# Will this change to a Trainium2 kernel pass its check?

The kernel runs 3 model parts in a row (loftr, citri, dsdec) on the 8 cores of one Trainium2 chip. It is written with Tile and Bass and kept as a source tree under src/, which a build step joins into one file. The check builds it, runs it in the instruction-level simulator with the race detector on, and compares the outputs with a reference. The source before the change passes.

## The change

~~~diff
--- a/src/citri/ffn.py
+++ b/src/citri/ffn.py
@@ -42,7 +42,7 @@
         out = a.f32(4 + o % 4)[:, 0:128]
         if o >= 4:
             nc.tensor.wait_ge(k.act, n.act + o - 3)
-        product(k, out, ((block(a.wdown, i, o), a.hidp[:, i, :], (k.act, n.act - 7 + i)) for i in range(8))).then_inc(k.pe, 1)
+        product(k, out, ((block(a.wdown, i, o), a.hidp[:, i, :], *[(k.act, n.act - 7 + i)] * (o == 0)) for i in range(8))).then_inc(k.pe, 1)
         nc.scalar.wait_ge(k.pe, n.pe + o + 1)
         nc.scalar.copy(a.psend[:, o, :], out).then_inc(k.act, 1)
     return n._replace(pe=n.pe + 8, act=n.act + 8)
--- a/src/dsdec/ffn.py
+++ b/src/dsdec/ffn.py
@@ -28,7 +28,7 @@
         g = a.vc3[:, VEC["g_m"] + 8 * i:VEC["g_m"] + 8 * i + 8]
         nc.vector.wait_ge(k.dve, n.dve + i + 1)
         nc.vector.tensor_tensor(a.xg2[:, h, :], a.xn[:, h, :], spread(g, 2, 48), OP.mult).then_inc(k.dve, 1)
-    product(k, a.f32(5)[:, 0:48], ((a.ones11[:], a.xnq[:, b, :], (k.act, n.act + b // 8 + 1)) for b in range(16))).then_inc(k.pe, 1)
+    product(k, a.f32(5)[:, 0:48], ((a.ones11[:], a.xnq[:, b, :], *[(k.act, n.act + b // 8 + 1)] * (b % 8 == 0)) for b in range(16))).then_inc(k.pe, 1)
     nc.scalar.wait_ge(k.pe, n.pe + 1)
     nc.scalar.activation(out=a.r4[:], in_=a.f32(5)[:, 0:48], func=AF.Ln, bias=a.eps[:, 1:2]).then_inc(k.act, 1)
     nc.scalar.wait_ge(k.act, n.act + 3)
@@ -40,7 +40,7 @@
     for w, load, bank in ((a.wgate, WGATE, 2), (a.wupg, WUP, 3)):
         stream.wait(nc.tensor, k, load)
         for o in range(3):
-            ins = product(k, a.f32(bank)[:, o * 48:o * 48 + 48], ((block(w, i, o), a.xg2[:, i, :], (k.dve, n.dve - 1 + i // 8)) for i in range(16)))
+            ins = product(k, a.f32(bank)[:, o * 48:o * 48 + 48], ((block(w, i, o), a.xg2[:, i, :], *[(k.dve, n.dve - 1 + i // 8)] * (i % 8 == 0)) for i in range(16)))
         ins.then_inc(k.pe, 1)
     nc.vector.wait_ge(k.act, n.act)
     for i, (out, bank) in enumerate(((a.gt, 2), (a.ut, 3))):
--- a/src/dsdec/query.py
+++ b/src/dsdec/query.py
@@ -26,7 +26,7 @@
     stream.wait(nc.tensor, k, WQ)
     for out, at, m in ((q, 0, 128), (r, 128, 64)):
         for h in range(2):
-            ins = product(k, out[:, h * 48:h * 48 + 48], ((a.wq3[:, i, h * 192 + at:h * 192 + at + m], a.xg[:, i, :], (k.dve, n.dve - 1 + i // 8)) for i in range(16)))
+            ins = product(k, out[:, h * 48:h * 48 + 48], ((a.wq3[:, i, h * 192 + at:h * 192 + at + m], a.xg[:, i, :], *[(k.dve, n.dve - 1 + i // 8)] * (i % 8 == 0)) for i in range(16)))
         ins.then_inc(k.pe, 1)
     nc.tensor.wait_ge(k.small.latent, 16)
     product(k, kv, ((a.xg[:, i, :], a.wkv[:, i, :]) for i in range(16))).then_inc(k.pe, 1)
--- a/src/loftr/mlp.py
+++ b/src/loftr/mlp.py
@@ -32,7 +32,7 @@
         out = a.f32(1 + o % 4)
         if o >= 4:
             nc.tensor.wait_ge(k.act, n.act + o - 3)
-        product(k, out[:, 0:NP + 1], ((block(a.wmup, i, o), a.h2[:, i, :], (k.dve, n.dve - 3 + i)) for i in range(4))).then_inc(k.pe, 1)
+        product(k, out[:, 0:NP + 1], ((block(a.wmup, i, o), a.h2[:, i, :], *[(k.dve, n.dve - 3 + i)] * (o == 0)) for i in range(4))).then_inc(k.pe, 1)
         at = VEC["b_mup"] + o
         nc.vector.wait_ge(k.pe, n.pe + o + 1)
         nc.vector.tensor_tensor(a.gb1[:, o:o + 1], out[:, NP:NP + 1], a.vc1[:, at:at + 1], OP.add).then_inc(k.dve, 1)
@@ -46,7 +46,7 @@
     for o in range(4):
         at = (o % 2) * NP
         out = a.f32(5 + o // 2)[:, at:at + NP]
-        ins = product(k, out, ((block(a.wmdown, i, o), a.hid1[:, i, :], (k.act, n.act - 7 + i)) for i in range(8)), start=False, shared=True)
+        ins = product(k, out, ((block(a.wmdown, i, o), a.hid1[:, i, :], *[(k.act, n.act - 7 + i)] * (o == 0)) for i in range(8)), start=False, shared=True)
         if o % 2:
             ins.then_inc(k.pe, 1)
     nc.vector.wait_ge(k.pe, n.pe + 1)
~~~

## Review

The change makes some tensor-engine waits conditional inside calls of product in six places. First question: where is product defined, and which files call it?

~~~text
$ grep -rnE 'product\(|def product|def block|def spread' src
src/citri/gate.py:17:    product(k, out, ((a.wsq[:, i, :], a.ysb[:, i:i + 1]) for i in range(8))).then_inc(k.pe, 1)
src/citri/conv.py:29:        ins = product(k, out, ((a.diag[:, b, j, :], a.y0c[:, b % 4, FIRST + j:FIRST + j + CONV_N]) for j in range(TAPS)))
src/citri/ffn.py:28:        product(k, out[:, 0:width], ((block(a.wup, i, o), x[:, i, 0:width], *ready[i]) for i in range(8))).then_inc(k.pe, 1)
src/citri/ffn.py:45:        product(k, out, ((block(a.wdown, i, o), a.hidp[:, i, :], (k.act, n.act - 7 + i)) for i in range(8))).then_inc(k.pe, 1)
src/citri/ffn.py:53:        product(k, out, ((block(a.wdown, i, o), a.hid2[:, i, :]) for i in range(8))).then_inc(k.pe, 1)
src/common/gemm.py:1:def product(k, out, pieces, start=True, stop=True, shared=False):
src/common/gemm.py:8:def block(w, i, o, size=128):
src/common/ops.py:6:def spread(ap, dim, n):
src/common/norms.py:6:    product(k, out, ((ones, r) for r in rounded)).then_inc(k.pe, 1)
src/common/norms.py:22:    product(k, out, ((ones, s, (k.act, after)) for s, after in squares)).then_inc(k.pe, 1)
src/loftr/norm.py:26:def blocks(k, t, half):
src/loftr/query.py:13:            ins = product(k, out, [(block(a.brow, 2, b), a.e0[:])] + [(block(a.wq, i, b), a.hT[:, i, :]) for i in range(4)])
src/loftr/kv.py:11:        product(k, out, [(a.e0[:, 0:m], a.brow[:, i, :], (sem, 32))] + [(a.hT[:, b, first:first + m], w[:, b, :], ready[b]) for b in range(4)]).then_inc(k.pe, 1)
src/loftr/kv.py:42:            ins = product(k, out, ((a.kk[:m, t, g * 128:g * 128 + 128], a.vv[:m, t, g, :]) for t, (_, m) in enumerate(TILES)))
src/loftr/mlp.py:35:        product(k, out[:, 0:NP + 1], ((block(a.wmup, i, o), a.h2[:, i, :], (k.dve, n.dve - 3 + i)) for i in range(4))).then_inc(k.pe, 1)
src/loftr/mlp.py:49:        ins = product(k, out, ((block(a.wmdown, i, o), a.hid1[:, i, :], (k.act, n.act - 7 + i)) for i in range(8)), start=False, shared=True)
src/loftr/state.py:13:    product(k, out, ((a.ident[:], a.sall[:, r, :]) for r in range(8))).then_inc(k.pe, 1)
src/dsdec/query.py:15:    product(k, a.f32(2)[:, 0:48], ((a.ones10[:], a.x3q[:, b, :]) for b in range(8))).then_inc(k.pe, 1)
src/dsdec/query.py:16:    product(k, a.f32(3)[0:48, 0:1], ((a.x3q[:, b, :], a.ones10[:, 0:1]) for b in range(8))).then_inc(k.pe, 1)
src/dsdec/query.py:29:            ins = product(k, out[:, h * 48:h * 48 + 48], ((a.wq3[:, i, h * 192 + at:h * 192 + at + m], a.xg[:, i, :], (k.dve, n.dve - 1 + i // 8)) for i in range(16)))
src/dsdec/query.py:32:    product(k, kv, ((a.xg[:, i, :], a.wkv[:, i, :]) for i in range(16))).then_inc(k.pe, 1)
src/dsdec/ffn.py:12:        ins = product(k, a.f32(4)[:, i * 48:i * 48 + 48], ((block(a.wo3, h, i), a.mixall[:, :, h * 6:h * 6 + 6]) for h in range(16)))
src/dsdec/ffn.py:31:    product(k, a.f32(5)[:, 0:48], ((a.ones11[:], a.xnq[:, b, :], (k.act, n.act + b // 8 + 1)) for b in range(16))).then_inc(k.pe, 1)
src/dsdec/ffn.py:43:            ins = product(k, a.f32(bank)[:, o * 48:o * 48 + 48], ((block(w, i, o), a.xg2[:, i, :], (k.dve, n.dve - 1 + i // 8)) for i in range(16)))
src/dsdec/ffn.py:64:        ins = product(k, a.f32(4)[:, i * 48:i * 48 + 48], ((block(a.wdown3, 3 * r + o, i)[0:p], a.hidall[0:p, r, o * 48:o * 48 + 48]) for r, o, p in rows))
src/dsdec/attend.py:67:        ins = product(k, a.f32(2)[:, h * 6:h * 6 + 6], ((a.wuv[c][:, h * 128:h * 128 + 128], a.ctxT[:, c, h:96:16]) for c in range(4)))
~~~

The grep showed product and block defined in src/common/gemm.py and product called in citri, loftr, dsdec and norms. The lines did not show how the third element is used. Next question: does product wait before each matmul on the tensor engine, and in what order?

~~~text
$ cat -n src/common/gemm.py | sed -n '1,30p'
1	def product(k, out, pieces, start=True, stop=True, shared=False):
2	    pieces = list(pieces)
3	    for i, (w, x, *waits) in enumerate(pieces):
4	        for sem, value in waits:
5	            k.nc.tensor.wait_ge(sem, value)
6	        ins = k.nc.tensor.matmul(out, w, x, start=start and i == 0, stop=stop and i == len(pieces) - 1, skip_group_check=shared)
7	    return ins
8	def block(w, i, o, size=128):
9	    return w[:, i, o * size:o * size + size]
~~~

The grep placed two product calls with waits in src/dsdec/ffn.py at lines 31 and 43. Next question: which engines produce a.xnq and a.xg2 there, in what order, and what counts do the waits use?

~~~text
$ cat -n src/dsdec/ffn.py | sed -n '1,80p'
1	from src.common import exchange, stream
2	from src.common.ops import AF, OP, spread
3	from src.dsdec.config import VEC
4	from src.dsdec.load import WDOWN, WGATE, WO, WUP
5	from src.common.gemm import block, product
6	def gather_mix(k):
7	    return exchange.broadcast(k.tc, (k.a.mixall[:], k.a.mixs[:].rearrange("p h b -> p (h b)"), exchange.GATHER))
8	def oproj(k, n, mark):
9	    nc, a = k.nc, k.a
10	    stream.wait(nc.tensor, k, WO)
11	    for i in range(2):
12	        ins = product(k, a.f32(4)[:, i * 48:i * 48 + 48], ((block(a.wo3, h, i), a.mixall[:, :, h * 6:h * 6 + 6]) for h in range(16)))
13	    ins.then_inc(k.pe, 1)
14	    nc.vector.wait_ge(k.pe, n.pe + 1)
15	    nc.vector.tensor_copy(a.os[:].rearrange("p i t -> p (i t)"), a.f32(4)[:, 0:96]).then_inc(mark, 1)
16	    return n._replace(pe=n.pe + 1)
17	def gather_o(k):
18	    exchange.broadcast(k.tc, (k.a.oall[:], k.a.os[:].rearrange("p i t -> p (i t)"), exchange.GATHER))
19	def norm(k, n):
20	    nc, a = k.nc, k.a
21	    o = a.oall[:].rearrange("p r (i t) -> p (r i) t", i=2)
22	    half = (slice(0, 8), slice(8, 16))
23	    for h in half:
24	        nc.vector.tensor_tensor(a.xn[:, h, :], a.x3[:], o[:, h, :], OP.add).then_inc(k.dve, 1)
25	    for i, h in enumerate(half):
26	        nc.scalar.wait_ge(k.dve, n.dve + i + 1)
27	        nc.scalar.activation(out=a.xnq[:, h, :], in_=a.xn[:, h, :], func=AF.Square).then_inc(k.act, 1)
28	        g = a.vc3[:, VEC["g_m"] + 8 * i:VEC["g_m"] + 8 * i + 8]
29	        nc.vector.wait_ge(k.dve, n.dve + i + 1)
30	        nc.vector.tensor_tensor(a.xg2[:, h, :], a.xn[:, h, :], spread(g, 2, 48), OP.mult).then_inc(k.dve, 1)
31	    product(k, a.f32(5)[:, 0:48], ((a.ones11[:], a.xnq[:, b, :], (k.act, n.act + b // 8 + 1)) for b in range(16))).then_inc(k.pe, 1)
32	    nc.scalar.wait_ge(k.pe, n.pe + 1)
33	    nc.scalar.activation(out=a.r4[:], in_=a.f32(5)[:, 0:48], func=AF.Ln, bias=a.eps[:, 1:2]).then_inc(k.act, 1)
34	    nc.scalar.wait_ge(k.act, n.act + 3)
35	    nc.scalar.activation(out=a.r4[:], in_=a.r4[:], func=AF.Exp, scale=-0.5).then_inc(k.act, 1)
36	    nc.scalar.preload_act_table_set("exp_and_others")
37	    return n._replace(pe=n.pe + 1, act=n.act + 4, dve=n.dve + 4)
38	def gate(k, n, mark):
39	    nc, a = k.nc, k.a
40	    for w, load, bank in ((a.wgate, WGATE, 2), (a.wupg, WUP, 3)):
41	        stream.wait(nc.tensor, k, load)
42	        for o in range(3):
43	            ins = product(k, a.f32(bank)[:, o * 48:o * 48 + 48], ((block(w, i, o), a.xg2[:, i, :], (k.dve, n.dve - 1 + i // 8)) for i in range(16)))
44	        ins.then_inc(k.pe, 1)
45	    nc.vector.wait_ge(k.act, n.act)
46	    for i, (out, bank) in enumerate(((a.gt, 2), (a.ut, 3))):
47	        nc.vector.wait_ge(k.pe, n.pe + i + 1)
48	        nc.vector.tensor_tensor(out[:], a.f32(bank)[:, 0:144].rearrange("p (o t) -> p o t", o=3), spread(a.r4[:], 1, 3), OP.mult).then_inc(k.dve, 1)
49	    nc.scalar.wait_ge(k.dve, n.dve + 1)
50	    nc.scalar.activation(out=a.tt[:], in_=a.gt[:], func=AF.Tanh, scale=0.5).then_inc(k.act, 1)
51	    nc.vector.wait_ge(k.act, n.act + 1)
52	    nc.vector.scalar_tensor_tensor(a.tt[:], a.tt[:], 1.0, a.gt[:], OP.add, OP.mult).then_inc(k.dve, 1)
53	    nc.vector.wait_ge(k.dve, n.dve + 3)
54	    nc.vector.scalar_tensor_tensor(a.hid3[:], a.tt[:], 0.5, a.ut[:], OP.mult, OP.mult).then_inc(mark, 1)
55	    return n._replace(pe=n.pe + 2, act=n.act + 1, dve=n.dve + 3)
56	def gather_hidden(k):
57	    return exchange.broadcast(k.tc, (k.a.hidall[:], k.a.hid3[:].rearrange("p o t -> p (o t)"), exchange.GATHER))
58	def down(k, n):
59	    nc, a = k.nc, k.a
60	    for o in range(3):
61	        stream.wait(nc.tensor, k, WDOWN + o)
62	    for i in range(2):
63	        rows = [(r, o, 128 if o < 2 else 96) for r in range(8) for o in range(3)]
64	        ins = product(k, a.f32(4)[:, i * 48:i * 48 + 48], ((block(a.wdown3, 3 * r + o, i)[0:p], a.hidall[0:p, r, o * 48:o * 48 + 48]) for r, o, p in rows))
65	    ins.then_inc(k.pe, 1)
66	    nc.vector.wait_ge(k.pe, n.pe + 1)
67	    nc.vector.tensor_copy(a.fs[:], a.f32(4)[:, 0:96]).then_inc(k.dve, 1)
68	    return n._replace(pe=n.pe + 1, dve=n.dve + 1)
~~~

gemm.py lines 3 to 6 issue each wait on the tensor engine directly before its matmul, so the change drops wait instructions and keeps the matmul order; ffn.py lines 26 to 30 showed the producers of xnq and xg2. Next question: in src/dsdec/query.py, who increments k.dve for a.xg, and what precedes the product at line 29?

~~~text
$ cat -n src/dsdec/query.py | sed -n '1,60p'
1	from src.common import exchange, stream
2	from src.common.ops import AF, OP, spread
3	from src.dsdec.config import VEC
4	from src.dsdec.load import WQ
5	from src.common.gemm import product
6	def norm(k, n):
7	    nc, a = k.nc, k.a
8	    nc.scalar.wait_ge(k.dve, n.dve)
9	    nc.scalar.activation(out=a.x3q[:], in_=a.x3[:], func=AF.Square).then_inc(k.act, 1)
10	    nc.vector.wait_ge(k.dve, n.dve)
11	    for i in range(2):
12	        g = a.vc3[:, VEC["g_a"] + 8 * i:VEC["g_a"] + 8 * i + 8]
13	        nc.vector.tensor_tensor(a.xg[:, 8 * i:8 * i + 8, :], a.x3[:], spread(g, 2, 48), OP.mult).then_inc(k.dve, 1)
14	    nc.tensor.wait_ge(k.act, n.act + 1)
15	    product(k, a.f32(2)[:, 0:48], ((a.ones10[:], a.x3q[:, b, :]) for b in range(8))).then_inc(k.pe, 1)
16	    product(k, a.f32(3)[0:48, 0:1], ((a.x3q[:, b, :], a.ones10[:, 0:1]) for b in range(8))).then_inc(k.pe, 1)
17	    for i, (out, src, m) in enumerate(((a.r3[:], a.f32(2)[:, 0:48], 128), (a.r3c[:], a.f32(3)[0:48, 0:1], 48))):
18	        nc.scalar.wait_ge(k.pe, n.pe + i + 1)
19	        nc.scalar.activation(out=out, in_=src, func=AF.Ln, bias=a.eps[:m, 1:2]).then_inc(k.act, 1)
20	        nc.scalar.wait_ge(k.act, n.act + 2 * i + 2)
21	        nc.scalar.activation(out=out, in_=out, func=AF.Exp, scale=-0.5).then_inc(k.act, 1)
22	    return n._replace(pe=n.pe + 2, act=n.act + 5, dve=n.dve + 2)
23	def project(k, n, mark):
24	    nc, a = k.nc, k.a
25	    q, r, kv = a.f32(4)[:, 0:96], a.f32(5)[0:64, 0:96], a.f32(6)[0:48, 0:72]
26	    stream.wait(nc.tensor, k, WQ)
27	    for out, at, m in ((q, 0, 128), (r, 128, 64)):
28	        for h in range(2):
29	            ins = product(k, out[:, h * 48:h * 48 + 48], ((a.wq3[:, i, h * 192 + at:h * 192 + at + m], a.xg[:, i, :], (k.dve, n.dve - 1 + i // 8)) for i in range(16)))
30	        ins.then_inc(k.pe, 1)
31	    nc.tensor.wait_ge(k.small.latent, 16)
32	    product(k, kv, ((a.xg[:, i, :], a.wkv[:, i, :]) for i in range(16))).then_inc(k.pe, 1)
33	    nc.vector.wait_ge(k.act, n.act - 2)
34	    for i, (out, src, m) in enumerate(((a.qn, q, 128), (a.qr, r, 64))):
35	        nc.vector.wait_ge(k.pe, n.pe + i + 1)
36	        nc.vector.tensor_tensor(out[:], src.rearrange("p (h t) -> p h t", h=2), spread(a.r3[0:m, :], 1, 2), OP.mult).then_inc(k.dve, 1)
37	    nc.scalar.wait_ge(k.act, n.act)
38	    nc.scalar.wait_ge(k.pe, n.pe + 3)
39	    nc.scalar.activation(out=a.kvs[:], in_=kv, func=AF.Copy, scale=a.r3c[:, 0:1]).then_inc(mark, 1)
40	    return n._replace(pe=n.pe + 3, dve=n.dve + 2)
41	def absorb(k, n, mark):
42	    nc, a = k.nc, k.a
43	    nc.tensor.wait_ge(k.dve, n.dve - 1)
44	    for c in range(4):
45	        for h in range(2):
46	            at = (2 * c + h) * 48
47	            ins = nc.tensor.matmul(a.f32(7)[:, at:at + 48], a.wukT[:, h, c * 128:c * 128 + 128], a.qn[:, h, :], start=True, stop=True)
48	    ins.then_inc(k.pe, 1)
49	    nc.tensor.wait_ge(k.dve, n.dve)
50	    nc.tensor.matmul(a.f32(0)[0:64, 0:96], a.turn[:], a.qr[:].rearrange("p h t -> p (h t)"), start=True, stop=True).then_inc(k.pe, 1)
51	    nc.scalar.wait_ge(k.pe, n.pe + 1)
52	    qs = a.qs[:].rearrange("p s i b -> p i s b")
53	    nc.scalar.copy(qs[:, 0:8], a.f32(7)[:, 0:384].rearrange("p (i s b) -> p i s b", i=8, s=8)).then_inc(mark, 1)
54	    nc.vector.wait_ge(k.pe, n.pe + 2)
55	    nc.vector.tensor_copy(qs[0:64, 8:10], a.f32(0)[0:64, 0:96].rearrange("p (i s b) -> p i s b", i=2, s=8)).then_inc(mark, 1)
56	    return n._replace(pe=n.pe + 2)
57	def scatter(k):
58	    exchange.broadcast(k.tc, (k.a.kvall[:], k.a.kvs[:], dict(rearrange="R (S b) c -> S b R c")),
59	                       (k.a.qall[:].rearrange("p r i b -> p r (i b)"), k.a.qs[:].rearrange("p s i b -> p (s i b)"), dict(rearrange="R p (S f) -> S p R f")))
~~~

Lines 24 to 30 of src/dsdec/ffn.py showed vector writes to xg2 counted on k.dve and scalar writes to xnq counted on k.act. Next question: in src/loftr/mlp.py, which increments of k.dve and k.act do the waits at lines 35 and 49 count, and which tiles do they cover?

~~~text
$ cat -n src/loftr/mlp.py | sed -n '1,70p'
1	from src.common import consts, norms, stream
2	from src.common.ops import AF, OP
3	from src.loftr.config import NP, VEC
4	from src.loftr.load import WMDOWN, WMUP
5	from src.common.gemm import block, product
6	def norm(k, n):
7	    nc, a = k.nc, k.a
8	    half = [a.f32(5 + h)[:, 0:2 * NP].rearrange("p (b c) -> p b c", b=2) for h in range(2)]
9	    nc.vector.wait_ge(k.pe, n.pe - 1)
10	    nc.vector.tensor_copy(a.x1b[:, 0:2, :], half[0]).then_inc(k.dve, 1)
11	    nc.scalar.wait_ge(k.pe, n.pe)
12	    nc.scalar.copy(a.x1b[:, 2:4, :], half[1]).then_inc(k.act, 1)
13	    n = n._replace(act=n.act + 1, dve=n.dve + 1)
14	    consts.warm(k, 1, 6)
15	    nc.tensor.wait_ge(k.act, n.act)
16	    nc.tensor.wait_ge(k.dve, n.dve)
17	    n = norms.mean(k, n, a.ones5[:], 7, NP, [a.x1b[:, b, :] for b in range(4)], a.mu1[:])
18	    consts.warm(k, 1, 16)
19	    n = norms.center(k, n, [(half[h], a.c1[:, 2 * h:2 * h + 2, :], a.mu1[:], 2) for h in range(2)],
20	                     [(a.c1[:, 2 * h:2 * h + 2, :], a.c1q[:, 2 * h:2 * h + 2, :], h + 1) for h in range(2)])
21	    n = norms.deviation(k, n, a.ones5[:], 0, NP, [(a.c1q[:, b, :], n.act - 1 + b // 2) for b in range(4)], a.eps[:, 0:1], a.rs2[:])
22	    consts.warm(k, 1, 16)
23	    return norms.scale(k, n, a.c1, a.rs2[:], a.h2, NP, a.vc1[:, VEC["g_m"]:VEC["g_m"] + 4])
24	def bias(k, n):
25	    k.nc.vector.wait_ge(k.act, n.act)
26	    k.nc.vector.tensor_copy(k.a.h2[:, :, NP:NP + 1], k.a.vc1[:, VEC["b_m"]:VEC["b_m"] + 4].unsqueeze(2)).then_inc(k.dve, 1)
27	    return n._replace(dve=n.dve + 1)
28	def up(k, n):
29	    nc, a = k.nc, k.a
30	    stream.wait(nc.tensor, k, WMUP)
31	    for o in range(8):
32	        out = a.f32(1 + o % 4)
33	        if o >= 4:
34	            nc.tensor.wait_ge(k.act, n.act + o - 3)
35	        product(k, out[:, 0:NP + 1], ((block(a.wmup, i, o), a.h2[:, i, :], (k.dve, n.dve - 3 + i)) for i in range(4))).then_inc(k.pe, 1)
36	        at = VEC["b_mup"] + o
37	        nc.vector.wait_ge(k.pe, n.pe + o + 1)
38	        nc.vector.tensor_tensor(a.gb1[:, o:o + 1], out[:, NP:NP + 1], a.vc1[:, at:at + 1], OP.add).then_inc(k.dve, 1)
39	        nc.scalar.wait_ge(k.dve, n.dve + o + 1)
40	        nc.scalar.activation(out=a.hid1[:, o, :], in_=out[:, 0:NP], func=AF.Gelu_apprx_tanh, bias=a.gb1[:, o:o + 1]).then_inc(k.act, 1)
41	    return n._replace(pe=n.pe + 8, act=n.act + 8, dve=n.dve + 8)
42	def down(k, n):
43	    nc, a = k.nc, k.a
44	    stream.wait(nc.tensor, k, WMDOWN)
45	    nc.scalar.preload_act_table_set("natural_log_exp_and_others")
46	    for o in range(4):
47	        at = (o % 2) * NP
48	        out = a.f32(5 + o // 2)[:, at:at + NP]
49	        ins = product(k, out, ((block(a.wmdown, i, o), a.hid1[:, i, :], (k.act, n.act - 7 + i)) for i in range(8)), start=False, shared=True)
50	        if o % 2:
51	            ins.then_inc(k.pe, 1)
52	    nc.vector.wait_ge(k.pe, n.pe + 1)
53	    nc.scalar.wait_ge(k.pe, n.pe + 2)
54	    for o in range(4):
55	        src = a.f32(5 + o // 2)[:, (o % 2) * NP:(o % 2) * NP + NP]
56	        bias = a.vc1[:, VEC["b_mdown"] + o:VEC["b_mdown"] + o + 1]
57	        if o < 2:
58	            nc.vector.tensor_scalar(a.y0c[:, o, :], src, bias, None, OP.add).then_inc(k.dve, 1)
59	        else:
60	            nc.scalar.activation(out=a.y0c[:, o, :], in_=src, func=AF.Identity, bias=bias).then_inc(k.act, 1)
61	    return n._replace(pe=n.pe + 2, act=n.act + 2, dve=n.dve + 2)
~~~

The grep placed the citri down product with waits in src/citri/ffn.py at line 45. Next question: which engine writes a.hidp, with which increments of k.act, and what stands before the product on the tensor engine?

~~~text
$ cat -n src/citri/ffn.py | sed -n '1,75p'
1	from src.citri.config import VEC
2	from src.citri.load import WDOWN, WUP
3	from src.common import exchange, stream
4	from src.common.ops import AF, OP
5	from src.common.sections import solo
6	from src.common.gemm import block, product
7	HALF = 16
8	def pair(k):
9	    with solo(k, "pair", k.a.h3[:], k.a.h3p[:]):
10	        exchange.to_partner(k, k.pair.credit, k.mark.h3, 1, k.a.h3p[:], k.a.h3[:], k.pair.h3)
11	        k.nc.gpsimd.nop().then_inc(k.mark.pair, 1)
12	    k.tc.no_sync_barrier()
13	def parts(k, n):
14	    with solo(k, "parts", k.a.psend[:], k.a.precv[:]):
15	        exchange.to_partner(k, None, k.act, n.act, k.a.precv[:], k.a.psend[:], k.pair.parts)
16	        k.nc.gpsimd.nop().then_inc(k.mark.parts, 1)
17	    k.tc.no_sync_barrier()
18	def up(k, n, own):
19	    nc, a = k.nc, k.a
20	    x, hid, width = (a.h3, a.hid2, 129) if own else (a.h3p, a.hidp, 128)
21	    if not own:
22	        nc.tensor.wait_ge(k.pair.h3, HALF)
23	    for o in range(8):
24	        out = a.f32(o % 4)
25	        if o >= 4 or not own:
26	            nc.tensor.wait_ge(k.act, n.act + o - 3)
27	        ready = [[(k.dve, n.dve - 7 + i), stream.landed(k, WUP + i // 4)] if own and o == 0 else [] for i in range(8)]
28	        product(k, out[:, 0:width], ((block(a.wup, i, o), x[:, i, 0:width], *ready[i]) for i in range(8))).then_inc(k.pe, 1)
29	        if own:
30	            at = VEC["b_up"] + o
31	            nc.vector.wait_ge(k.pe, n.pe + o + 1)
32	            nc.vector.tensor_tensor(a.gb2[:, o:o + 1], out[:, 128:129], a.vc2[:, at:at + 1], OP.add).then_inc(k.dve, 1)
33	            nc.scalar.wait_ge(k.dve, n.dve + o + 1)
34	        nc.scalar.wait_ge(k.pe, n.pe + o + 1)
35	        nc.scalar.activation(out=hid[:, o, :], in_=out[:, 0:128], func=AF.Gelu_apprx_tanh, bias=a.gb2[:, o:o + 1]).then_inc(k.act, 1)
36	    return n._replace(pe=n.pe + 8, act=n.act + 8, dve=n.dve + (8 if own else 0))
37	def partial(k, n):
38	    nc, a = k.nc, k.a
39	    nc.tensor.wait_ge(k.dve, n.dve)
40	    stream.wait(nc.tensor, k, WDOWN)
41	    for o in range(8):
42	        out = a.f32(4 + o % 4)[:, 0:128]
43	        if o >= 4:
44	            nc.tensor.wait_ge(k.act, n.act + o - 3)
45	        product(k, out, ((block(a.wdown, i, o), a.hidp[:, i, :], (k.act, n.act - 7 + i)) for i in range(8))).then_inc(k.pe, 1)
46	        nc.scalar.wait_ge(k.pe, n.pe + o + 1)
47	        nc.scalar.copy(a.psend[:, o, :], out).then_inc(k.act, 1)
48	    return n._replace(pe=n.pe + 8, act=n.act + 8)
49	def down(k, n):
50	    nc, a = k.nc, k.a
51	    for o in range(8):
52	        out = a.f32(o)[:, 0:128]
53	        product(k, out, ((block(a.wdown, i, o), a.hid2[:, i, :]) for i in range(8))).then_inc(k.pe, 1)
54	    nc.vector.wait_ge(k.pair.parts, HALF)
55	    for o in range(8):
56	        nc.vector.wait_ge(k.pe, n.pe + o + 1)
57	        bias = a.vc2[:, VEC["b_down"] + o:VEC["b_down"] + o + 1]
58	        nc.vector.scalar_tensor_tensor(a.yT[:, o, :], a.f32(o)[:, 0:128], bias, a.precv[:, o, :], OP.add, OP.add, accum_out=a.ysum[:, o:o + 1]).then_inc(k.dve, 1)
59	    return n._replace(pe=n.pe + 8, dve=n.dve + 8)
~~~

The files read showed that in citri and loftr the o loops keep the waits at o 0, and in dsdec the first use of each half keeps its wait; xg is counted on k.dve at lines 11 to 13 of query.py. Next question: what do the docs say about in-order issue, reordering or prefetch on the tensor engine?

~~~text
$ grep -rnE '[Ii]n.order|[Rr]eorder|out.of.order|program order|prefetch|pull.?ahead' docs
(library or docs, not printed)
~~~

Next question: where in src are the sections, semaphores k.act, k.dve and k.pe set up, and where are any semaphores cleared or reset between phases?

~~~text
$ grep -rnE 'sem_clear|clear|reset|alloc_semaphore|semaphore|tile_critical|critical|def solo|def section|pe=0|act=0' src
src/common/sections.py:2:def section(k, name, banks, names, *ready):
src/common/sections.py:4:    return k.tc.tile_critical(name=name, done=done)
src/common/sections.py:5:def solo(k, mark, *tensors):
src/common/sections.py:6:    return k.tc.tile_critical(name=mark, done={(getattr(k.mark, mark), 1): list(tensors)})
src/common/kernel.py:15:            return SimpleNamespace(**{n: tc.alloc_semaphore(f"{kind}_{n}", **options) for n in names.split()})
src/common/kernel.py:18:        self.pe, self.act, self.dve, self.pool = (tc.alloc_semaphore(f"at_{n}") for n in Counts._fields)
src/common/kernel.py:19:        self.ring = [tc.alloc_semaphore(f"ring{i}") for i in range(RING)]
src/common/kernel.py:20:        self.go = tc.alloc_semaphore("go")
~~~

The docs pages say the tensor queue may pull weight loads ahead of running matmuls while matmuls start and end in program order; src lines show no clear of a semaphore by name, and sections use tc.tile_critical. The earlier docs grep pointed to docs/trainium-docs/engines/01-tensor-engine.md lines 389 to 406 on the reorder window. Next question: do those lines say in which order matmuls start and end?

~~~text
$ cat -n docs/trainium-docs/engines/01-tensor-engine.md | sed -n '385,412p'
(library or docs, not printed)
~~~

Hazards: stale reads of hidp, h2, hid1, xg, xg2, xnq; weight loads pulled ahead; a reused count; a section reordered. The order inside a critical section is still open. Next question: which lines of the Tile page describe tile_critical, whether its instructions keep the written order, and which waits are left to the author?

~~~text
$ grep -rnE 'tile_critical|written order|critical section' docs
(library or docs, not printed)
~~~

The tensor page says matmuls start and end in order, and the earlier Tile grep pointed to 02-tile.md line 118. Next question: do lines 112 to 172 keep the written order in a section with done?

~~~text
$ cat -n docs/trainium-docs/programming-models/02-tile.md | sed -n '112,172p'
(library or docs, not printed)
~~~

mlp.py line 23 writes h2 through norms.scale. Next question: do the lines of src/common/norms.py write h2 block b in the order that n.dve - 3 + i assumes, with one increment a block?

~~~text
$ cat -n src/common/norms.py | sed -n '1,40p'
1	from src.common.ops import AF, OP, spread
2	from src.common.gemm import product
3	def mean(k, n, ones, bank, width, rounded, mu):
4	    nc = k.nc
5	    out = k.a.f32(bank)[:, 0:width]
6	    product(k, out, ((ones, r) for r in rounded)).then_inc(k.pe, 1)
7	    nc.scalar.wait_ge(k.pe, n.pe + 1)
8	    nc.scalar.copy(mu, out).then_inc(k.act, 1)
9	    return n._replace(pe=n.pe + 1, act=n.act + 1)
10	def center(k, n, parts, squares):
11	    nc = k.nc
12	    nc.vector.wait_ge(k.act, n.act)
13	    for src, out, mu, m in parts:
14	        nc.vector.tensor_tensor(out, src, spread(mu, 1, m), OP.subtract).then_inc(k.dve, 1)
15	    for src, out, after in squares:
16	        nc.scalar.wait_ge(k.dve, n.dve + after)
17	        nc.scalar.activation(out=out, in_=src, func=AF.Square).then_inc(k.act, 1)
18	    return n._replace(act=n.act + len(squares), dve=n.dve + len(parts))
19	def deviation(k, n, ones, bank, width, squares, eps, rstd):
20	    nc = k.nc
21	    out = k.a.f32(bank)[:, 0:width]
22	    product(k, out, ((ones, s, (k.act, after)) for s, after in squares)).then_inc(k.pe, 1)
23	    nc.scalar.wait_ge(k.pe, n.pe + 1)
24	    nc.scalar.activation(out=rstd, in_=out, func=AF.Ln, bias=eps).then_inc(k.act, 1)
25	    nc.scalar.wait_ge(k.act, n.act + 1)
26	    nc.scalar.activation(out=rstd, in_=rstd, func=AF.Exp, scale=-0.5).then_inc(k.act, 1)
27	    return n._replace(pe=n.pe + 1, act=n.act + 2)
28	def scale(k, n, c, rstd, out, width, gain):
29	    nc = k.nc
30	    nc.vector.wait_ge(k.act, n.act)
31	    blocks = c.shape[1]
32	    for b in range(blocks):
33	        nc.vector.scalar_tensor_tensor(out[:, b, 0:width], c[:, b, :], gain[:, b:b + 1], rstd, OP.mult, OP.mult).then_inc(k.dve, 1)
34	    return n._replace(dve=n.dve + blocks)
~~~

norms.py lines 32 to 34 write h2 blocks in order, one k.dve increment each. Each dropped wait repeats a value that the same tensor queue already met. The question left for the check is whether the race detector carries an earlier wait to later matmuls of that queue, which no printed line states.

## Verdict

1. The change drops tensor-engine waits inside product; gemm.py lines 3 to 6 show matmul order and operands unchanged.
2. Stale hidp, h2 or hid1: before, each o repeated the waits. Now o = 0 waits for each i, ending at n.act (citri/ffn.py 45, loftr/mlp.py 49) or n.dve (mlp.py 35), before any o = 1 matmul. Writers: ffn.py 35, norms.py 33 in block order, mlp.py 26 and 40.
3. Stale xg, xg2 or xnq: one increment covers eight blocks (query.py 11 to 13, dsdec/ffn.py 26 to 30). Waits stay at indices 0 and 8, so 1 to 7 and 9 to 15 follow them.
4. Count reuse: the values kept are those of the old first pass, and a grep for clear or reset in src matched nothing. Repeats of a met value add nothing.
5. PSUM reuse: the o >= 4 waits remain at citri/ffn.py 44 and loftr/mlp.py 34.
6. Blocking: no wait is added or moved, so no new cycle opens.
7. Weightiest risk: order on one queue. 02-tile.md line 118 leaves bodies raw; 01-tensor-engine.md line 405 keeps matmuls ordered. Weight loads may run ahead, but in the changed products these tiles are the x operand, not the weights w. The detector's rule was not read; it likely carries engine order. The kernel likely passes.

Forecast: passes.

## The check

~~~text
tile_stack_loftr_citri_dsdec.py: 37 modules, 1489 lines
Relative error of output 0 in the simulator: 2.718e-03
Relative error of output 1 in the simulator: 3.253e-03
Relative error of output 2 in the simulator: 4.538e-03
1 passed
~~~

## What the pass rests on

The check passed with all three output errors under 5e-3, so the first pass's waits carried the later passes as far as the check can see; a pass does not prove why. The kept waits of citri partial look decisive. Question: which cache lines in src/dsdec use banks and counts?

~~~text
$ grep -rnE 'def |wait_ge|then_inc|return|f32|bf\(|transpose|columns' src/dsdec/cache.py
3:from src.common import transposes
4:def keys(k, n, bank):
7:    transposes.turn(k, bank, ((a.wuk[:, c, h, :], h * 512 + c * 128) for h in range(2) for c in range(4))).then_inc(k.pe, 1)
8:    nc.vector.wait_ge(k.pe, n.pe + 1)
9:    nc.vector.tensor_copy(a.wukT[:].rearrange("p h c -> p (h c)"), a.bf(bank)).then_inc(k.dve, 1)
10:    return n._replace(pe=n.pe + 1, dve=n.dve + 1)
11:def latents(k, n, first, banks):
16:            bank = a.bf(pair[h])
17:            nc.tensor.wait_ge(*((k.dve, n.dve + left) if h else (k.act, n.act + left)))
21:            transposes.turn(k, pair[h], ((a.lat[b][:, j, cols[c]], c * 512 + j * 128) for c in range(2) for j in range(4))).then_inc(k.pe, 1)
23:            engine.wait_ge(k.pe, n.pe + 2 * i + h + 1)
26:                copy(a.latT[:, b, 2 * h:2 * h + 2, at:at + 256], src[:, :, s * 256:s * 256 + 256]).then_inc(sem, 1)
28:    return n._replace(pe=n.pe + 2 * m, act=n.act + 2 * m, dve=n.dve + 2 * m)
29:def rotary(k, n, banks):
33:        bank = a.bf(banks[i])
34:        transposes.turn(k, banks[i], ((a.rot[:, 2 * i + b, j, :], b * 512 + j * 128) for b in range(2) for j in range(4))).then_inc(k.pe, 1)
36:        engine.wait_ge(k.pe, n.pe + i + 1)
39:            copy(a.rotT[:, 2 * i:2 * i + 2, at:at + 256], src[:, :, s * 256:s * 256 + 256]).then_inc(sem, 1)
40:    return n._replace(pe=n.pe + 3, act=n.act + 2, dve=n.dve + 4)
~~~

Next question: which class names and texts does the stub of the race detector give for an unordered read and write of SBUF?

~~~text
$ grep -rnE '^class |RaceCondition|unordered|not ordered' lib/concourse/race_detector.pyi
(library or docs, not printed)
~~~

The cache lines showed a vector copy out of a bank at line 9 and, at lines 26 and 39, copies whose engine the listing does not name; the stub lines showed RaceCondition and its subclasses, with no text of an SBUF report. In citri/ffn.py the tensor waits of up reach n.act + 4, four increments short of its last. Question: does the check name a race on hidp once the kept waits of partial go?

The waits kept at o = 0 in partial, citri/ffn.py line 45, order the tensor engine's reads of hidp blocks 0 to 7 after the scalar writes at line 35. In up, line 26 at o = 7 waits for n.act + 7 - 3 = n.act + 4, so the scalar writes of blocks 4 to 7 are not covered; line 39 waits on k.dve. Without the kept waits the matmul on hidp block 4 is unordered with its write. The kernel should fail as a data race, or as an uninitialized read if the tensor engine arrives first.

~~~diff
--- a/src/citri/ffn.py
+++ b/src/citri/ffn.py
@@ -42,7 +42,7 @@
         out = a.f32(4 + o % 4)[:, 0:128]
         if o >= 4:
             nc.tensor.wait_ge(k.act, n.act + o - 3)
-        product(k, out, ((block(a.wdown, i, o), a.hidp[:, i, :], *[(k.act, n.act - 7 + i)] * (o == 0)) for i in range(8))).then_inc(k.pe, 1)
+        product(k, out, ((block(a.wdown, i, o), a.hidp[:, i, :]) for i in range(8))).then_inc(k.pe, 1)
         nc.scalar.wait_ge(k.pe, n.pe + o + 1)
         nc.scalar.copy(a.psend[:, o, :], out).then_inc(k.act, 1)
     return n._replace(pe=n.pe + 8, act=n.act + 8)
~~~

The build should succeed and the run should stop with a data race, RaceCondition, between a tensor matmul reading hidp at block 4 or later and the scalar Gelu write; an uninitialized read of hidp is the less likely outcome.

~~~text
tile_stack_loftr_citri_dsdec.py: 37 modules, 1489 lines
E   concourse.bass_interp.WorkerRaceCondition: Worker process crashed during simulation: 2 (exit code 1), 3 (exit code 1), 4 (exit code 1), 5 (exit code 1)
E   Worker 2 raised bass_rust.RaceCondition: Single-core race (core 1)
E   READ(timed_kernel/hidp_177) without proper synchronization with prior op WRITE(timed_kernel/hidp_177) which is Activation instruction #82, but this READ is only synchronized with Activation instructions through #81.
E   Prior Instruction I-2684 : ACT Activation wait:S[at_pe]>=61 out=[dt.bfloat16@timed_kernel/hidp_177_set+512:[[1024, 128], [1, 128]]] in=[dt.float32@bank0_set:[[512, 128], [1, 128]], dt.float32@timed_kernel/gb2_174_set+4:[[8, 128], [1, 1]], 1, 0] func=ActivationFunctionType.Gelu_apprx_tanh  update:S[at_act]++1 layer=timed_kernel
E   Current Instruction I-2724 :  PE Matmult out=[dt.float32@bank4_set:[[512, 128], [1, 128]]] in=[dt.bfloat16@timed_kernel/hidp_177_set+512:[[1024, 128], [1, 128]], dt.bfloat16@timed_kernel/wdown_206_set+4096:[[8192, 128], [1, 128]]] start_tensor_calc=False stop_tensor_calc=False tile_size=(128, 128) tile_position=(0, 0)  layer=timed_kernel
E   Prior WRITE AP: PhysicalAccessPattern(ap=[[1024, 128], [1, 128]], offset=512, dtype=dt.bfloat16, dynamic_ap_info=None, memref='timed_kernel/hidp_177', memsetref='timed_kernel/hidp_177_set', shape_register=None, bass_ap=None)
E   Current READ AP: PhysicalAccessPattern(ap=[[1024, 128], [1, 128]], offset=512, dtype=dt.bfloat16, dynamic_ap_info=None, memref='timed_kernel/hidp_177', memsetref='timed_kernel/hidp_177_set', shape_register=None, bass_ap=None)
E   Shadow view of prior WRITE:968
E   Shadow view of current READ:968
E   Prior Instruction Traceback:
E     File "test_sim_stack_loftr_citri_dsdec.py", line 1161, in test_tile_stack_loftr_citri_dsdec
E       _rtest()
E     File "test_sim_stack_loftr_citri_dsdec.py", line 867, in test_tile_stack_loftr_citri_dsdec
E       _ret = tile_stack_loftr_citri_dsdec_kernel(tc, ins, outs)
E     File "src/main.py:9, in tile_stack_loftr_citri_dsdec_kernel
E       schedule__run(common_kernel__Kernel(tc, ins, outs))
E     File "src/schedule.py:154, in schedule__run
E       n = schedule__half(k, n)
E     File "src/schedule.py:84, in schedule__half
E       n = citri_ffn__up(k, n, False)
E     File "src/citri/ffn.py:35, in citri_ffn__up
E       nc.scalar.activation(out=hid[:, o, :], in_=out[:, 0:128], func=common_ops__AF.Gelu_apprx_tanh, bias=a.gb2[:, o:o + 1]).then_inc(k.act, 1)
E   Current Instruction Traceback:
E     File "test_sim_stack_loftr_citri_dsdec.py", line 1161, in test_tile_stack_loftr_citri_dsdec
E       _rtest()
E     File "test_sim_stack_loftr_citri_dsdec.py", line 867, in test_tile_stack_loftr_citri_dsdec
E       _ret = tile_stack_loftr_citri_dsdec_kernel(tc, ins, outs)
E     File "src/main.py:9, in tile_stack_loftr_citri_dsdec_kernel
E       schedule__run(common_kernel__Kernel(tc, ins, outs))
E     File "src/schedule.py:154, in schedule__run
E       n = schedule__half(k, n)
E     File "src/schedule.py:85, in schedule__half
E       n = citri_ffn__partial(k, n)
E     File "src/citri/ffn.py:45, in citri_ffn__partial
E       common_gemm__product(k, out, ((common_gemm__block(a.wdown, i, o), a.hidp[:, i, :]) for i in range(8))).then_inc(k.pe, 1)
E     File "src/common/gemm.py:6, in common_gemm__product
E       ins = k.nc.tensor.matmul(out, w, x, start=start and i == 0, stop=stop and i == len(pieces) - 1, skip_group_check=shared)
E   caused by RuntimeError: in instruction I-2724: OpDebugInfo(OpDebugInfoData { op_name: None, tensorizer_id: None, filename: Some("tile_stack_loftr_citri_dsdec.py"), lineno: Some(171), bass_funcname: Some("common_gemm__product"), kernel_name: Some("test_tile_stack_loftr_citri_dsdec:timed_kernel"), 
E   (The other workers' errors are in this exception's `raised`, and on stderr.)
1 failed
~~~

## Why

In src/citri/ffn.py, line 45 of partial keeps its k.act waits at o = 0, one before each of that pass's matmuls on hidp, the last for n.act. gemm.py lines 3 to 6 issue waits and matmuls on the tensor engine in list order, so the matmuls of o = 1 to 7 come after waits for the same values. The changed kernel passed. With the o = 0 waits removed too, worker 2 (core 1) raised RaceCondition: the matmul's read of hidp at offset 512, block 4, was synchronized with Activation instructions only through #81, while the Gelu write was #82. The runs do not isolate the other blocks' waits or the loftr and dsdec edits. Here partial held with hidp's waits ahead of its first reads, repeated later or not, and failed with all of them gone.

Read before the verdict: src/common/gemm.py:1-30, src/dsdec/ffn.py:1-80, src/dsdec/query.py:1-60, src/loftr/mlp.py:1-70, src/citri/ffn.py:1-75, docs/trainium-docs/engines/01-tensor-engine.md:385-412, docs/trainium-docs/programming-models/02-tile.md:112-172, src/common/norms.py:1-40.
